# Will this change to a Trainium2 kernel pass its check?

The kernel runs 3 model parts in a row (gte, moonl, ernie) on the 8 cores of one Trainium2 chip. It is written with Tile and Bass and kept as a source tree under src/, which a build step joins into one file. The check builds it, runs it in the instruction-level simulator with the race detector on, and compares the outputs with a reference. The source before the change passes.

## The change

~~~diff
--- a/src/common/exchange.py
+++ b/src/common/exchange.py
@@ -1,12 +1,11 @@
 ALL = [list(range(8))]
-def send(tc, pieces, out):
-    with tc.collective(replica_groups=ALL, shared_outs=[out], sems=1) as cc:
-        total = 0
-        for dst, src, form, pattern in pieces:
-            total += cc.remote_dma_broadcast_einops(dst, src, remote_sem=cc.sems[0], **{form: pattern})
-        cc.wait_inc(cc.sems[0], total, acquire=[out])
-def gather(tc, out, mine):
-    send(tc, [(out, mine, "repeat", "R p f -> S p R f")], out)
-def scatter(tc, out, mine):
-    send(tc, [(out, mine, "rearrange", "R p S f -> S p R f")], out)
+def opened(tc, landing, sems):
+    return tc.collective(replica_groups=ALL, shared_outs=landing, sems=sems)
+def send(cc, sem, out, mine, form, pattern):
+    n = cc.remote_dma_broadcast_einops(out, mine, remote_sem=cc.sems[sem], **{form: pattern})
+    cc.wait_inc(cc.sems[sem], n, acquire=[out])
+def gather(cc, sem, out, mine):
+    send(cc, sem, out, mine, "repeat", "R p f -> S p R f")
+def scatter(cc, sem, out, mine):
+    send(cc, sem, out, mine, "rearrange", "R p S f -> S p R f")
 
--- a/src/ernie/load.py
+++ b/src/ernie/load.py
@@ -13,8 +13,10 @@
     nc.gpsimd.tensor_scalar(c.turn[:], c.ident[:], p.cols[:, 0:1], None, OP.mult)
     nc.gpsimd.tensor_tensor(c.turn[:], c.turn[:], p.turn_a[:], OP.add)
 def load_weights(nc, p, ins):
-    for w, name in ((p.wq, "q"), (p.wk, "k"), (p.wv, "v"), (p.wo, "o")):
+    for w, name in ((p.wq, "q"), (p.wk, "k"), (p.wv, "v")):
         nc.sync.dma_start(out=w[:], in_=ins["ernie_w_" + name][:].rearrange("(c p) n -> p c n", p=128))
+def load_mix_weights(nc, p, ins):
+    nc.sync.dma_start(out=p.wo[:], in_=ins["ernie_w_o"][:].rearrange("(c p) n -> p c n", p=128))
 def load_ffn_weights(nc, p, ins):
     for w, name in ((p.gate, "gate"), (p.up, "up"), (p.down, "down")):
         nc.sync.dma_start(out=w[:], in_=ins["ernie_w_" + name][:].rearrange("(c p) n -> p c n", p=128))
--- a/src/moonl/plan.py
+++ b/src/moonl/plan.py
@@ -11,18 +11,18 @@
     p.up = a.at("w1", 22016, "moonl_up", [128, 8, 352])
     p.down = a.at("w1", 27648, "moonl_down", [128, 3, 1024])
     p.wo = a.at("w0", 0, "moonl_wo", [128, 8, 1024])
-    p.cs = a.at("act", 35840, "moonl_cs", [128, 2, 4, 16])
-    p.cs8 = a.at("act", 36096, "moonl_cs8", [128, 2, 4, 128])
-    p.cos = a.at("act", 38144, "moonl_cos", [128, 512])
-    p.sin = a.at("act", 39168, "moonl_sin", [128, 512])
-    p.own_cs = a.at("act", 40192, "moonl_own_cs", [64, 2, 16])
-    p.own_cs4 = a.at("act", 40256, "moonl_own_cs4", [64, 2, 64])
-    p.own_cos = a.at("act", 40512, "moonl_own_cos", [64, 64])
-    p.own_sin = a.at("act", 40640, "moonl_own_sin", [64, 64])
+    p.cs = a.at("act", 38400, "moonl_cs", [128, 2, 4, 16])
+    p.cs8 = a.at("act", 38656, "moonl_cs8", [128, 2, 4, 128])
+    p.cos = a.at("act", 40704, "moonl_cos", [128, 512])
+    p.sin = a.at("act", 41728, "moonl_sin", [128, 512])
+    p.own_cs = a.at("act", 42752, "moonl_own_cs", [64, 2, 16])
+    p.own_cs4 = a.at("act", 42816, "moonl_own_cs4", [64, 2, 64])
+    p.own_cos = a.at("act", 43072, "moonl_own_cos", [64, 64])
+    p.own_sin = a.at("act", 43200, "moonl_own_sin", [64, 64])
     p.sq = a.at("act", 22336, "moonl_sq", [128, 8, 64])
     p.r = a.at("act", 23360, "moonl_r", [128, 64], F32)
     p.h = a.at("act", 23616, "moonl_h", [128, 8, 64])
-    p.lk = a.at("act", 24640, "moonl_lk", [128, 3, 64])
+    p.lk = a.at("act", 43328, "moonl_lk", [128, 3, 64])
     p.kt_own = [a.at("act", 25024 + 256 * i, f"moonl_kt_own{i}", [32, 64], F32) for i in range(2)]
     p.h_all = a.at("rx", 16384, "moonl_h_all", [128, 8, 512])
     p.lk_all = a.at("rx", 24576, "moonl_lk_all", [128, 3, 512])
--- a/src/schedule.py
+++ b/src/schedule.py
@@ -25,8 +25,12 @@
 def run(tc, ins, outs):
     nc = tc.nc
     a, s = Arena(nc), sems.alloc(tc)
-    c, g = consts.place(a), gte_plan.place(a)
-    y0_dram = nc.dram_tensor("y0_gathered", [8, 80, 768], BF)
+    c, g, m, e = consts.place(a), gte_plan.place(a), moonl_plan.place(a), ernie_plan.place(a)
+    y0_dram, y1_dram = nc.dram_tensor("y0_gathered", [8, 80, 768], BF), nc.dram_tensor("y1_gathered", [8, 64, 1024], BF)
+    landing = [t[:] for t in (*g.mix, g.x1_all, g.y_all, y0_dram, m.h_all, m.lk_all, m.mix, m.h2_all, m.y_all, y1_dram, e.x_all, e.z_all, e.y_all)]
+    with tc.manual_schedule(), exchange.opened(tc, landing, 14) as cc:
+        program(tc, nc, ins, outs, cc, a, s, c, g, m, e, y0_dram, y1_dram)
+def program(tc, nc, ins, outs, cc, a, s, c, g, m, e, y0_dram, y1_dram):
     pid = nc.sync.partition_id()
     gte_rows.run(tc, nc, c, g, a, s, ins, nc.vector.partition_id())
     consts.build(nc, c)
@@ -34,59 +38,57 @@
     gte_mix.load_weights(nc, g, ins)
     gte_ffn.load_weights(nc, g, ins)
     gte_project.run(tc, nc, c, g, a, s)
+    moonl_load.load_weights(nc, m, ins)
+    moonl_load.load_ffn_weights(nc, m, ins)
+    ernie_load.load_angles(nc, e, ins)
     consts.vector_columns(nc, c, a.bank_bf(7))
     gte_attend.run(nc, c, g, a)
-    exchange.send(tc, [(g.mix[i][:], g.mix_send[i][:], "rearrange", "R p S i -> S p R i") for i in range(1)], g.mix[0][:])
-    exchange.send(tc, [(g.mix[1][:], g.mix_send[1][:], "rearrange", "R p S i -> S p R i")], g.mix[1][:])
+    for i in range(2):
+        exchange.scatter(cc, i, g.mix[i][:], g.mix_send[i][:])
     gte_mix.run(nc, c, g, a)
-    exchange.gather(tc, g.x1_all[:], g.x1[:].rearrange("p m r -> p (m r)"))
+    exchange.gather(cc, 2, g.x1_all[:], g.x1[:].rearrange("p m r -> p (m r)"))
+    moonl_load.load_mix_weights(nc, m, ins)
+    moonl_load.load_angles(nc, m, ins, pid)
     gte_ffn.run(nc, g, a)
-    exchange.scatter(tc, g.y_all[:], g.y_send[:])
-    gte_finish.run(nc, c, g, a)
-    gte_finish.rows(nc, c, g, a)
-    exchange.send(tc, [(y0_dram[:], g.y0_rows[:], "repeat", "R p f -> S R p f")], y0_dram[:])
-    gte_finish.store(nc, y0_dram, outs[0])
-    m = moonl_plan.place(a)
-    y1_dram = nc.dram_tensor("y1_gathered", [8, 64, 1024], BF)
-    moonl_load.load_angles(nc, m, ins, pid)
-    moonl_load.load_weights(nc, m, ins)
-    moonl_load.load_mix_weights(nc, m, ins)
-    moonl_load.load_ffn_weights(nc, m, ins)
+    exchange.scatter(cc, 3, g.y_all[:], g.y_send[:])
     moonl_load.pack(nc, m)
     moonl_load.spread_angles(nc, m)
     moonl_load.turn_angles(nc, c, m, a)
     nc.gpsimd.memset(m.lk[:], 0.0)
+    gte_finish.run(nc, c, g, a)
     moonl_enter.normed(nc, c, m, a, g.y0)
-    exchange.gather(tc, m.h_all[:], m.h[:].rearrange("p k i -> p (k i)"))
+    exchange.gather(cc, 4, m.h_all[:], m.h[:].rearrange("p k i -> p (k i)"))
     moonl_enter.latents(nc, c, m, a)
-    exchange.send(tc, [(m.lk_all[:].rearrange("p k (r i) -> p k r i", r=8), m.lk[:], "repeat", "R p k i -> S p k R i")], m.lk_all[:])
-    moonl_project.run(nc, m, a)
-    moonl_attend.run(nc, c, m, a)
-    exchange.scatter(tc, m.mix[:], m.mix_send[:])
-    moonl_mix.run(nc, c, m, a, g.y0)
-    exchange.gather(tc, m.h2_all[:], m.h2[:].rearrange("p k i -> p (k i)"))
-    moonl_ffn.run(nc, m, a)
-    exchange.scatter(tc, m.y_all[:], m.y_send[:])
-    moonl_finish.run(nc, c, m, a)
-    moonl_finish.rows(nc, c, m, a)
-    exchange.send(tc, [(y1_dram[:], m.y1_rows[:], "repeat", "R p f -> S R p f")], y1_dram[:])
-    nc.sync.dma_start(out=outs[1][:].rearrange("(r p) f -> r p f", r=8), in_=y1_dram[:])
-    e = ernie_plan.place(a)
-    ernie_load.load_angles(nc, e, ins)
+    exchange.send(cc, 5, m.lk_all[:].rearrange("p k (r i) -> p k r i", r=8), m.lk[:], "repeat", "R p k i -> S p k R i")
+    gte_finish.rows(nc, c, g, a)
+    exchange.send(cc, 6, y0_dram[:], g.y0_rows[:], "repeat", "R p f -> S R p f")
     ernie_load.load_weights(nc, e, ins)
     ernie_load.load_ffn_weights(nc, e, ins)
+    moonl_project.run(nc, m, a)
+    ernie_load.load_mix_weights(nc, e, ins)
+    moonl_attend.run(nc, c, m, a)
+    exchange.scatter(cc, 7, m.mix[:], m.mix_send[:])
+    gte_finish.store(nc, y0_dram, outs[0])
     ernie_load.load_values(nc, e, ins)
     ernie_load.build_turn(nc, c, e, a.bank_bf(7))
+    moonl_mix.run(nc, c, m, a, g.y0)
+    exchange.gather(cc, 8, m.h2_all[:], m.h2[:].rearrange("p k i -> p (k i)"))
+    moonl_ffn.run(nc, m, a)
+    exchange.scatter(cc, 9, m.y_all[:], m.y_send[:])
     ernie_load.turn_keys(nc, c, e, a, ins)
+    moonl_finish.run(nc, c, m, a)
     ernie_enter.slices(nc, e, m.y1)
-    exchange.scatter(tc, e.x_all[:], e.x_send[:])
+    exchange.scatter(cc, 10, e.x_all[:], e.x_send[:])
+    moonl_finish.rows(nc, c, m, a)
     ernie_enter.normed(nc, c, e, a)
     ernie_enter.project(nc, c, e, a)
+    exchange.send(cc, 11, y1_dram[:], m.y1_rows[:], "repeat", "R p f -> S R p f")
     ernie_attend.run(nc, c, e, a)
     ernie_mix.part(nc, c, e, a)
-    exchange.gather(tc, e.z_all[:], e.z_part[:])
+    exchange.gather(cc, 12, e.z_all[:], e.z_part[:])
+    nc.sync.dma_start(out=outs[1][:].rearrange("(r p) f -> r p f", r=8), in_=y1_dram[:])
     ernie_mix.normed(nc, c, e, a)
     ernie_ffn.run(nc, e, a)
-    exchange.gather(tc, e.y_all[:], e.y_part[:])
+    exchange.gather(cc, 13, e.y_all[:], e.y_part[:])
     ernie_finish.run(nc, c, e, a, outs[2])
 
~~~

## Review

The change moves every exchange into one collective with 14 semaphores, places all plans up front, and shifts weight loads earlier under a manual schedule. How does the arena place a tile, and does it order two tiles that share bytes?

~~~text
$ cat -n src/common/arena.py | sed -n '1,28p'
1	from concourse import mybir
2	BF, F32 = mybir.dt.bfloat16, mybir.dt.float32
3	REGIONS = {
4	    "const": (0, 4096),
5	    "w0": (4096, 38912),
6	    "w1": (43008, 33792),
7	    "w2": (76800, 18432),
8	    "kv": (95232, 42240),
9	    "rx": (137472, 28928),
10	    "act": (166400, 45312),
11	}
12	SIZE = 211712
13	class Arena:
14	    def __init__(self, nc):
15	        slab = nc.alloc_sbuf_tensor("arena", [128, SIZE], mybir.dt.uint8)
16	        self.nc, self.base = nc, nc.lookup_mloc(slab).addr
17	        self.pair = [nc.alloc_psum_tensor(f"pair{i}", [128, 1024], F32) for i in range(4)]
18	    def at(self, region, offset, name, shape, dtype=BF):
19	        start, size = REGIONS[region]
20	        bytes_ = mybir.dt.size(dtype)
21	        for n in shape[1:]:
22	            bytes_ *= n
23	        assert offset % 32 == 0 and offset + bytes_ <= size, (region, name, offset, bytes_)
24	        return self.nc.alloc_sbuf_tensor_at(name, shape, dtype, offset=self.base + start + offset)
25	    def bank(self, i):
26	        return self.pair[i // 2][:, 512 * (i % 2) : 512 * (i % 2) + 512]
27	    def bank_bf(self, i):
28	        return self.bank(i).bitcast(BF)
~~~

The arena gives each tile a raw fixed address in a region; line 23 asserts a 32-byte aligned offset and an end within the region, so overlap is not prevented at lines 18-24. Which bytes of act, w0, w1, w2, kv and rx does the gte plan use?

~~~text
$ cat -n src/gte/plan.py | sed -n '1,47p'
1	from types import SimpleNamespace
2	from src.common.arena import BF, F32
3	def place(a):
4	    p = SimpleNamespace()
5	    p.wq = a.at("w0", 0, "gte_wq", [128, 6, 384])
6	    p.wk = a.at("w0", 4608, "gte_wk", [128, 6, 384])
7	    p.wv = a.at("w0", 9216, "gte_wv", [128, 6, 192])
8	    p.wo_a = a.at("w0", 11520, "gte_wo_a", [128, 4, 768])
9	    p.wo_b = a.at("w0", 17664, "gte_wo_b", [64, 4, 768])
10	    p.gate = a.at("w0", 23808, "gte_gate", [128, 6, 384])
11	    p.up = a.at("w0", 28416, "gte_up", [128, 6, 384])
12	    p.down = a.at("w0", 33024, "gte_down", [128, 3, 768])
13	    p.rows = a.at("kv", 0, "gte_rows", [128, 5, 768])
14	    p.cs = a.at("kv", 7680, "gte_cs", [128, 2, 5, 32])
15	    p.cs4 = a.at("kv", 8320, "gte_cs4", [128, 2, 5, 128])
16	    p.xt = a.at("kv", 10880, "gte_xt", [128, 6, 640])
17	    p.xq = a.at("kv", 18560, "gte_xq", [128, 6, 320])
18	    p.cst = a.at("kv", 22400, "gte_cst", [128, 2, 640])
19	    p.csq = a.at("kv", 24960, "gte_csq", [128, 2, 320])
20	    p.qt = a.at("kv", 26240, "gte_qt", [128, 2, 320])
21	    p.kt = a.at("kv", 27520, "gte_kt", [128, 2, 640])
22	    p.va = a.at("kv", 30080, "gte_va", [128, 5, 3, 128])
23	    p.t = [a.at("kv", 33920 + 1280 * i, f"gte_t{i}", [128, 320], F32) for i in range(4)]
24	    p.brow = a.at("kv", 39040, "gte_brow", [1, 2, 384])
25	    p.bv = a.at("kv", 40576, "gte_bv", [1, 192])
26	    p.bcol = a.at("kv", 40960, "gte_bcol", [128, 6], F32)
27	    p.xown = a.at("kv", 40992, "gte_xown", [128, 6, 80])
28	    p.pt = [a.at("act", 3200 * i, f"gte_pt{i}", [128, 5, 320]) for i in range(3)]
29	    p.diag = [a.at("act", 17792 + 640 * i, f"gte_diag{i}", [128, 320]) for i in range(3)]
30	    p.negm = a.at("act", 19712, "gte_negm", [128, 16], F32)
31	    p.rec = a.at("act", 19776, "gte_rec", [64, 320], F32)
32	    p.mix_send = [a.at("act", 21056, "gte_mix_send0", [128, 8, 40]), a.at("act", 21696, "gte_mix_send1", [64, 8, 40])]
33	    p.mix = [a.at("rx", 27648, "gte_mix0", [128, 8, 40]), a.at("rx", 28288, "gte_mix1", [64, 8, 40])]
34	    p.zb = a.at("act", 22336, "gte_zb", [128, 6, 80])
35	    p.c = a.at("act", 23296, "gte_c", [128, 6, 80], F32)
36	    p.sq = a.at("act", 25216, "gte_sq", [128, 6, 80])
37	    p.r = a.at("act", 26176, "gte_r", [128, 80], F32)
38	    p.n = a.at("act", 26496, "gte_n", [128, 6, 80], F32)
39	    p.x1 = a.at("act", 28416, "gte_x1", [128, 6, 80])
40	    p.y0 = a.at("act", 29376, "gte_y0", [128, 6, 80])
41	    p.y0_rows = a.at("act", 30336, "gte_y0_rows", [80, 768])
42	    p.x1_all = a.at("rx", 0, "gte_x1_all", [128, 8, 480])
43	    p.act = [a.at("act", 31872 + 1280 * i, f"gte_act{i}", [128, 320], F32) for i in range(2)]
44	    p.hid = a.at("act", 34432, "gte_hid", [128, 3, 640])
45	    p.y_send = a.at("act", 0, "gte_y_send", [128, 8, 480])
46	    p.y_all = a.at("rx", 8192, "gte_y_all", [128, 8, 480])
47	    return p
~~~

Which bytes does the moonl plan take, before the change moves its angle tiles and moonl_lk?

~~~text
$ cat -n src/moonl/plan.py | sed -n '1,48p'
1	from types import SimpleNamespace
2	from src.common.arena import BF, F32
3	def place(a):
4	    p = SimpleNamespace()
5	    p.wq = a.at("w1", 0, "moonl_wq", [128, 8, 192])
6	    p.wq4 = a.at("w1", 3072, "moonl_wq4", [128, 8, 256])
7	    p.wkv = a.at("w1", 7168, "moonl_wkv", [128, 8, 320])
8	    p.lift = a.at("w1", 12288, "moonl_lift", [128, 2, 256])
9	    p.lift4 = a.at("w1", 13312, "moonl_lift4", [128, 2, 256])
10	    p.gate = a.at("w1", 16384, "moonl_gate", [128, 8, 352])
11	    p.up = a.at("w1", 22016, "moonl_up", [128, 8, 352])
12	    p.down = a.at("w1", 27648, "moonl_down", [128, 3, 1024])
13	    p.wo = a.at("w0", 0, "moonl_wo", [128, 8, 1024])
14	    p.cs = a.at("act", 35840, "moonl_cs", [128, 2, 4, 16])
15	    p.cs8 = a.at("act", 36096, "moonl_cs8", [128, 2, 4, 128])
16	    p.cos = a.at("act", 38144, "moonl_cos", [128, 512])
17	    p.sin = a.at("act", 39168, "moonl_sin", [128, 512])
18	    p.own_cs = a.at("act", 40192, "moonl_own_cs", [64, 2, 16])
19	    p.own_cs4 = a.at("act", 40256, "moonl_own_cs4", [64, 2, 64])
20	    p.own_cos = a.at("act", 40512, "moonl_own_cos", [64, 64])
21	    p.own_sin = a.at("act", 40640, "moonl_own_sin", [64, 64])
22	    p.sq = a.at("act", 22336, "moonl_sq", [128, 8, 64])
23	    p.r = a.at("act", 23360, "moonl_r", [128, 64], F32)
24	    p.h = a.at("act", 23616, "moonl_h", [128, 8, 64])
25	    p.lk = a.at("act", 24640, "moonl_lk", [128, 3, 64])
26	    p.kt_own = [a.at("act", 25024 + 256 * i, f"moonl_kt_own{i}", [32, 64], F32) for i in range(2)]
27	    p.h_all = a.at("rx", 16384, "moonl_h_all", [128, 8, 512])
28	    p.lk_all = a.at("rx", 24576, "moonl_lk_all", [128, 3, 512])
29	    p.qt = [a.at("act", 1024 * h, f"moonl_qt{h}", [96, 512]) for h in range(2)]
30	    p.kt = [a.at("act", 2048 + 1024 * h, f"moonl_kt{h}", [96, 512]) for h in range(2)]
31	    p.t = [a.at("act", 4096 + 2048 * i, f"moonl_t{i}", [64, 512], F32) for i in range(2)]
32	    p.va = a.at("act", 8192, "moonl_va", [128, 4, 2, 128])
33	    p.pt = [a.at("act", 10240 + 2560 * h, f"moonl_pt{h}", [128, 1280]) for h in range(2)]
34	    p.diag = [a.at("act", 15360 + 1024 * h, f"moonl_diag{h}", [128, 512]) for h in range(2)]
35	    p.negm = a.at("act", 17408, "moonl_negm", [128, 8], F32)
36	    p.rec = a.at("act", 17440, "moonl_rec", [64, 512], F32)
37	    p.mix_send = a.at("act", 19488, "moonl_mix_send", [128, 8, 64])
38	    p.mix = a.at("rx", 27648, "moonl_mix", [128, 8, 64])
39	    p.z = a.at("act", 25536, "moonl_z", [128, 8, 64], F32)
40	    p.h2 = a.at("act", 27584, "moonl_h2", [128, 8, 64])
41	    p.h2_all = a.at("rx", 0, "moonl_h2_all", [128, 8, 512])
42	    p.act = [a.at("act", 28608 + 2048 * i, f"moonl_act{i}", [128, 512], F32) for i in range(2)]
43	    p.hid = a.at("act", 32704, "moonl_hid", [128, 3, 512])
44	    p.y_send = a.at("act", 0, "moonl_y_send", [128, 8, 512])
45	    p.y_all = a.at("rx", 8192, "moonl_y_all", [128, 8, 512])
46	    p.y1 = a.at("act", 20512, "moonl_y1", [128, 8, 64])
47	    p.y1_rows = a.at("act", 40768, "moonl_y1_rows", [64, 1024])
48	    return p
~~~

Which bytes does the ernie plan take, now that it is placed up front and its loads move earlier?

~~~text
$ cat -n src/ernie/plan.py | sed -n '1,46p'
1	from types import SimpleNamespace
2	from src.common.arena import BF, F32
3	def place(a):
4	    p = SimpleNamespace()
5	    p.wq = a.at("w0", 16384, "ernie_wq", [128, 8, 1024])
6	    p.wk = a.at("w0", 32768, "ernie_wk", [128, 8, 128])
7	    p.wv = a.at("w0", 34816, "ernie_wv", [128, 8, 128])
8	    p.wo = a.at("w1", 0, "ernie_wo", [128, 8, 1024])
9	    p.gate = a.at("w2", 0, "ernie_gate", [128, 8, 384])
10	    p.up = a.at("w2", 6144, "ernie_up", [128, 8, 384])
11	    p.down = a.at("w2", 12288, "ernie_down", [128, 3, 1024])
12	    p.v = a.at("kv", 0, "ernie_v", [128, 6, 11, 128])
13	    p.kt = a.at("kv", 16896, "ernie_kt", [128, 6, 1408])
14	    p.k = [a.at("kv", 33792 + 2816 * i, f"ernie_k{i}", [128, 11, 128]) for i in range(3)]
15	    p.x_send = a.at("act", 8192, "ernie_x_send", [128, 8, 48])
16	    p.x_all = a.at("rx", 16384, "ernie_x_all", [128, 8, 48])
17	    p.sq = a.at("act", 8960, "ernie_sq", [128, 8, 24])
18	    p.r = a.at("act", 9344, "ernie_r", [128, 24], F32)
19	    p.h = a.at("act", 9440, "ernie_h", [128, 8, 6])
20	    p.qk = a.at("act", 9536, "ernie_qk", [128, 54])
21	    p.qkr = a.at("act", 9664, "ernie_qkr", [128, 54])
22	    p.vn = a.at("act", 9792, "ernie_vn", [128, 6], F32)
23	    p.top = a.at("act", 9824, "ernie_top", [128, 48])
24	    p.negm = a.at("act", 9920, "ernie_negm", [48, 1], F32)
25	    p.diag = a.at("act", 9952, "ernie_diag", [48, 48])
26	    p.pt = a.at("act", 10048, "ernie_pt", [128, 6, 11, 8])
27	    p.pn = a.at("act", 11104, "ernie_pn", [128, 48], F32)
28	    p.tot = a.at("act", 11296, "ernie_tot", [128, 48], F32)
29	    p.o = a.at("act", 11488, "ernie_o", [128, 48], F32)
30	    p.mix = a.at("act", 11680, "ernie_mix", [128, 48])
31	    p.z_part = a.at("act", 11776, "ernie_z_part", [128, 48], F32)
32	    p.z_all = a.at("rx", 17408, "ernie_z_all", [128, 8, 48], F32)
33	    p.z = a.at("act", 11968, "ernie_z", [128, 8, 24], F32)
34	    p.h2 = a.at("act", 12736, "ernie_h2", [128, 8, 24])
35	    p.act = a.at("act", 13120, "ernie_act", [128, 72], F32)
36	    p.hid = a.at("act", 13408, "ernie_hid", [128, 3, 24])
37	    p.y_part = a.at("act", 13568, "ernie_y_part", [128, 192], F32)
38	    p.y_all = a.at("rx", 19456, "ernie_y_all", [128, 8, 192], F32)
39	    p.y = a.at("act", 14336, "ernie_y", [128, 192], F32)
40	    p.y2 = a.at("act", 15104, "ernie_y2", [128, 8, 24])
41	    p.y2_rows = a.at("act", 42816, "ernie_y2_rows", [24, 1024])
42	    p.cs = a.at("const", 2720, "ernie_cs", [2, 64])
43	    p.cs2 = a.at("const", 2848, "ernie_cs2", [2, 128])
44	    p.cols = a.at("const", 3104, "ernie_cols", [128, 2], F32)
45	    p.turn_a = a.at("const", 3136, "ernie_turn_a", [128, 128])
46	    return p
~~~

The plans showed rx overlaps between gte, moonl and ernie landing tiles, act overlaps of the moved moonl angle tiles with moonl_y1_rows, and w0, w1 and kv reuse by earlier loads. Where do lib/ and its stubs define the collective, wait_inc and manual_schedule?

~~~text
$ grep -rnE 'def (collective|wait_inc|manual_schedule|tile_critical|remote_dma_broadcast_einops|alloc_semaphore|__enter__|__exit__|release)\b|class .*Collective' lib/concourse
(library or docs, not printed)
~~~

The search pointed to lib/concourse/tile.py lines 603, 727 and 952 and to lib/concourse/tile_rust.pyi lines 667, 734 and 849. What does tile.py say of the collective context?

~~~text
$ cat -n lib/concourse/tile.py | sed -n '600,679p'
(library or docs, not printed)
~~~

Lines 603-679 say that a collective's ready signal and transfers go out on Pool, that a token keeps them and the wait markers in program order there, and that Tile tracks sends without local_sem on a few completion semaphores. What do the pages in docs say of manual_schedule and of tensors placed at one address?

~~~text
$ grep -rnE 'manual_schedule|alloc_sbuf_tensor_at|done=|take_collective_slots|ring of collective' docs
(library or docs, not printed)
~~~

The hits in docs/trainium-docs/programming-models/02-tile.md at lines 118-194 cover critical sections, aliases and manual order. What do lines 144-200 require of aliases and of engine order?

~~~text
$ cat -n docs/trainium-docs/programming-models/02-tile.md | sed -n '133,206p'
(library or docs, not printed)
~~~

Line 154 of 02-tile.md calls two tensors aliases if alloc_sbuf_tensor_at put them on shared bytes under different names (not if the kernel builds its own SBTensorHandle); outside a critical section's body with done= and at its edges, Tile orders their accesses as if they overlapped in one tensor. Line 184 says that in a manual_schedule region the listed engines, or all if none is listed, issue in written order. Which lines in moonl use the w1 tiles wq, wq4, wkv, lift and lift4, the moved angle tiles and lk?

~~~text
$ grep -rnE 'p\.(wq4?|wkv|lift4?|cs8?|cos|sin|own_[a-z0-9]+|lk|lk_all|h_all|kt_own)\b|c\.turn|\.wq|\.wkv|\.lift' src/moonl
src/moonl/project.py:4:    h = p.h_all[:].rearrange("p r (k i) -> p r k i", k=8)
src/moonl/project.py:8:            nc.tensor.matmul(out, p.wq4[:, k, 128 * m : 128 * m + 128], h[:, :, k, :], start=k == 0, stop=k == 7)
src/moonl/project.py:11:    nc.vector.tensor_tensor(p.t[0][:], turned[0:64], p.cos[0:64, :], OP.mult)
src/moonl/project.py:12:    nc.vector.tensor_tensor(p.t[1][:], turned[64:128], p.sin[64:128, :], OP.mult)
src/moonl/project.py:17:    lat = p.lk_all
src/moonl/project.py:20:        nc.tensor.matmul(out, p.lift4[:, k, 0:128], lat[:, k, :], start=k == 0, stop=k == 1)
src/moonl/project.py:28:            nc.tensor.matmul(bank[:, j, :], p.lk_all[:, k, 128 * j : 128 * j + 128], p.lift4[:, k, 128:256], start=k == 0, stop=k == 1)
src/moonl/plan.py:5:    p.wq = a.at("w1", 0, "moonl_wq", [128, 8, 192])
src/moonl/plan.py:6:    p.wq4 = a.at("w1", 3072, "moonl_wq4", [128, 8, 256])
src/moonl/plan.py:7:    p.wkv = a.at("w1", 7168, "moonl_wkv", [128, 8, 320])
src/moonl/plan.py:8:    p.lift = a.at("w1", 12288, "moonl_lift", [128, 2, 256])
src/moonl/plan.py:9:    p.lift4 = a.at("w1", 13312, "moonl_lift4", [128, 2, 256])
src/moonl/plan.py:14:    p.cs = a.at("act", 35840, "moonl_cs", [128, 2, 4, 16])
src/moonl/plan.py:15:    p.cs8 = a.at("act", 36096, "moonl_cs8", [128, 2, 4, 128])
src/moonl/plan.py:16:    p.cos = a.at("act", 38144, "moonl_cos", [128, 512])
src/moonl/plan.py:17:    p.sin = a.at("act", 39168, "moonl_sin", [128, 512])
src/moonl/plan.py:18:    p.own_cs = a.at("act", 40192, "moonl_own_cs", [64, 2, 16])
src/moonl/plan.py:19:    p.own_cs4 = a.at("act", 40256, "moonl_own_cs4", [64, 2, 64])
src/moonl/plan.py:20:    p.own_cos = a.at("act", 40512, "moonl_own_cos", [64, 64])
src/moonl/plan.py:21:    p.own_sin = a.at("act", 40640, "moonl_own_sin", [64, 64])
src/moonl/plan.py:25:    p.lk = a.at("act", 24640, "moonl_lk", [128, 3, 64])
src/moonl/plan.py:26:    p.kt_own = [a.at("act", 25024 + 256 * i, f"moonl_kt_own{i}", [32, 64], F32) for i in range(2)]
src/moonl/plan.py:27:    p.h_all = a.at("rx", 16384, "moonl_h_all", [128, 8, 512])
src/moonl/plan.py:28:    p.lk_all = a.at("rx", 24576, "moonl_lk_all", [128, 3, 512])
src/moonl/enter.py:17:            nc.tensor.matmul(down[0 : hi - lo, m, :], p.wkv[:, k, lo:hi], p.h[:, k, :], start=k == 0, stop=k == 7)
src/moonl/enter.py:20:    norm.rms_apply(nc, down, consts.columns(c, "moonl_g_c"), p.r[:], p.lk, (0, 1))
src/moonl/enter.py:21:    nc.vector.tensor_tensor(p.kt_own[0][:], down[0:32, 2, :], p.own_cos[0:32, :], OP.mult)
src/moonl/enter.py:22:    nc.vector.tensor_tensor(p.kt_own[1][:], down[32:64, 2, :], p.own_sin[32:64, :], OP.mult)
src/moonl/enter.py:23:    nc.vector.tensor_tensor(p.lk[0:32, 2, :], p.kt_own[0][:], p.kt_own[1][:], OP.add)
src/moonl/load.py:5:        nc.sync.dma_start(out=p.cs[:, i], in_=ins[name][:].rearrange("(t p) e -> p t e", p=128))
src/moonl/load.py:6:        nc.sync.dma_start(out=p.own_cs[:, i, :], in_=ins[name][bass.ds(pid * 64, 64), :])
src/moonl/load.py:9:    nc.sync.dma_start(out=p.wkv[:, :, 0:288], in_=by_rows("moonl_w_kv"))
src/moonl/load.py:10:    nc.sync.dma_start(out=p.wq[:], in_=by_rows("moonl_w_q"))
src/moonl/load.py:11:    nc.sync.dma_start(out=p.lift[:], in_=by_rows("moonl_w_lift"))
src/moonl/load.py:21:    q = p.wq[:].rearrange("p c (h e) -> p c h e", h=2)
src/moonl/load.py:22:    nc.gpsimd.tensor_copy(p.wq4[:, :, 0:128].rearrange("p c (h e) -> p c h e", h=2), q[:, :, :, 0:64])
src/moonl/load.py:23:    nc.gpsimd.tensor_copy(p.wq4[:, :, 128:192].rearrange("p c (h e) -> p c h e", h=2), q[:, :, :, 64:96])
src/moonl/load.py:25:        out = p.wq4[:, :, 192:256].rearrange("p c (h s e) -> p c h s e", h=2, s=2)[:, :, :, side, :]
src/moonl/load.py:27:        nc.gpsimd.tensor_copy(p.wkv[:, :, 288 + 16 * side : 304 + 16 * side], p.wkv[:, :, 272 - 16 * side : 288 - 16 * side])
src/moonl/load.py:28:    lift = p.lift[:].rearrange("p c (h s e) -> p c h s e", h=2, s=2)
(45 lines in all)
~~~

The 40 printed lines put lift4 and wq4 in project.py and wkv in enter.py, but five matches were cut, so the list is not complete. ernie_wo now loads over those bytes before attention: does src/moonl/attend.py read any w1 tile, or lk_all?

~~~text
$ cat -n src/moonl/attend.py | sed -n '1,34p'
1	from concourse import mybir
2	from src.moonl.config import SCALE
3	OP, ACT, AX = mybir.AluOpType, mybir.ActivationFunctionType, mybir.AxisListType
4	START = (0, 512, 896, 1152)
5	def row_max(nc, c, p, a, h):
6	    for i in range(4):
7	        s, tile = a.bank(4 + i % 2), slice(128 * i, 128 * i + 128)
8	        nc.tensor.matmul(s[:, 0 : 128 * i + 128], p.qt[h][:, tile], p.kt[h][:, 0 : 128 * i + 128], start=True, stop=False)
9	        nc.tensor.matmul(s[:, tile], c.ident[:], c.mask[:], start=False, stop=True)
10	        m = p.negm[:, 4 * h + i : 4 * h + i + 1]
11	        nc.vector.tensor_reduce(m, s[:, 0 : 128 * i + 128], AX.X, OP.max, negate=True)
12	        nc.gpsimd.tensor_scalar(p.diag[h][:, tile], c.ident[:], m, None, OP.mult)
13	def weights(nc, c, p, a, h):
14	    for j in range(4):
15	        n = 512 - 128 * j
16	        s = a.bank(6 + j % 2)[:, 0:n]
17	        nc.tensor.matmul(s, p.kt[h][:, 128 * j : 128 * j + 128], p.qt[h][:, 128 * j : 512], start=True, stop=False)
18	        nc.tensor.matmul(s, c.ones[:], p.diag[h][:, 128 * j : 512], start=False, stop=False)
19	        nc.tensor.matmul(s[:, 0:128], c.ident[:], c.mask_t[:], start=False, stop=True)
20	        nc.scalar.activation(p.pt[h][:, START[j] : START[j] + n], s, ACT.Exp, scale=SCALE)
21	def mix(nc, p, a, h):
22	    o = a.bank(h)
23	    for j in range(4):
24	        n = 512 - 128 * j
25	        nc.tensor.matmul(o[:, 128 * j : 512], p.va[:, j, h, :], p.pt[h][:, START[j] : START[j] + n], start=j == 0, stop=j == 3)
26	    nc.vector.reciprocal(p.rec[:], o[64:128])
27	    out = p.mix_send[64 * h : 64 * h + 64].rearrange("p s i -> p (s i)")
28	    nc.vector.tensor_tensor(out, o[0:64], p.rec[:], OP.mult)
29	def run(nc, c, p, a):
30	    for h in range(2):
31	        row_max(nc, c, p, a, h)
32	    for h in range(2):
33	        weights(nc, c, p, a, h)
34	        mix(nc, p, a, h)
~~~

src/moonl/attend.py reads no w1 tile and no rx tile. gte_finish.run now follows the moonl angle work, and rows follows the latents exchange. Which act bytes do these two functions of src/gte/finish.py write and read, and which residual do they need?

~~~text
$ cat -n src/gte/finish.py | sed -n '1,18p'
1	from src.common import consts, norm
2	from src.gte.mix import scratch
3	def run(nc, c, p, a):
4	    flat = a.bank(0)[:, 0:480]
5	    for r in range(8):
6	        nc.tensor.matmul(flat, c.ident[:], p.y_all[:, r, :], start=r == 0, stop=False)
7	    nc.tensor.matmul(flat, c.ident[:], p.x1[:].rearrange("p m r -> p (m r)"), start=False, stop=True)
8	    z = flat.rearrange("p (m r) -> p m r", m=6)
9	    stat = [a.bank(1)[:, 0:80], a.bank(2)[:, 0:80]]
10	    norm.layer_norm(nc, c, z, scratch(p), consts.columns(c, "gte_g_m"), consts.columns(c, "gte_b_m"), c.eps_gte[:], stat, p.y0[:])
11	def rows(nc, c, p, a):
12	    bank = a.bank_bf(3)
13	    for m in range(6):
14	        nc.tensor.transpose(bank[0:80, 128 * m : 128 * m + 128], p.y0[:, m, :], c.ident[:])
15	    nc.vector.tensor_copy(p.y0_rows[:], bank[0:80, 0:768])
16	def store(nc, gathered, out):
17	    nc.sync.dma_start(out=out[128:640, :].rearrange("(s i) d -> s i d", s=8), in_=gathered[:, 0:64, :])
18	    nc.sync.dma_start(out=out[0:128, :].rearrange("(s i) d -> s i d", s=8), in_=gathered[:, 64:80, :])
~~~

rows reads gte_y0 into bank 3 and gte_y0_rows. moonl_wo now loads over w0 bytes 0 to 16384 after gte_mix, and rx tiles are reused without new ready signals. Where in src/gte are wq, wk, wv, wo_a, x1_all, mix, y_all and xown read?

~~~text
$ grep -rnE 'p\.(wq|wk|wv|wo_a|wo_b|x1_all|mix|y_all|xown|hid|y_send)\b' src/gte
src/gte/mix.py:5:    nc.sync.dma_start(out=p.wo_a[:], in_=by_group[0:128])
src/gte/mix.py:6:    nc.sync.dma_start(out=p.wo_b[:], in_=by_group[128:192])
src/gte/mix.py:11:    nc.tensor.matmul(a.bank(2)[:, 0:480], c.ident[:], p.xown[:].rearrange("p k i -> p (k i)"), start=True, stop=False, skip_group_check=True)
src/gte/mix.py:15:            nc.tensor.matmul(z[:, m, :], p.wo_a[:, g, cols], p.mix[0][:, 2 * g : 2 * g + 2, :], start=False, stop=False, skip_group_check=True)
src/gte/mix.py:16:            nc.tensor.matmul(z[:, m, :], p.wo_b[:, g, cols], p.mix[1][:, 2 * g : 2 * g + 2, :], start=False, stop=g == 3, skip_group_check=True)
src/gte/project.py:7:        w, x = (p.wk, p.xt) if what == "k" else (p.wq, p.xq)
src/gte/project.py:20:            nc.tensor.matmul(out, p.xt[:, k, 128 * j : 128 * j + 128], p.wv[:, k, :], start=k == 0 and j % 2 == 0, stop=False, skip_group_check=True)
src/gte/project.py:56:        done[(s.pe[0], 9)] = whole(p.wk, p.wq, p.xt, p.xq, *a.pair)
src/gte/project.py:57:        done[(s.pe[1], 5)] = whole(p.wv, p.xt, p.bv, c.ones, *a.pair)
src/gte/rows.py:9:    w = [(p.wk[:, :, 0:192], stream.by_rows(ins["gte_w_k"][:])), (p.wq[:, :, 0:192], stream.by_rows(ins["gte_w_q"][:]))]
src/gte/rows.py:11:    last = [(p.bv[:], ins["gte_b_v"][:].unsqueeze(0)), (p.wv[:], stream.by_rows(ins["gte_w_v"][:]))]
src/gte/rows.py:14:TENSORS = lambda p: [p.rows] * 5 + [p.cs] * 2 + [p.wk, p.wq, p.brow, p.brow, p.bv, p.wv]
src/gte/rows.py:62:    packed, cols, order = s.dve[1], a.bank(7), ((BIAS, p.brow[:]), (WK, p.wk[:]), (WQ, p.wq[:]))
src/gte/rows.py:81:    nc.vector.tensor_copy(p.xown[:], p.xt[:, :, bass.ds(80 * pid, 80)]).then_inc(s.dve[1], 1)
src/gte/rows.py:99:        done[(s.dve[1], 16)] = whole(p.wk, p.wq, p.brow, p.bcol, p.xq, p.csq, p.xown, p.xt, p.cst, *a.pair)
src/gte/plan.py:5:    p.wq = a.at("w0", 0, "gte_wq", [128, 6, 384])
src/gte/plan.py:6:    p.wk = a.at("w0", 4608, "gte_wk", [128, 6, 384])
src/gte/plan.py:7:    p.wv = a.at("w0", 9216, "gte_wv", [128, 6, 192])
src/gte/plan.py:8:    p.wo_a = a.at("w0", 11520, "gte_wo_a", [128, 4, 768])
src/gte/plan.py:9:    p.wo_b = a.at("w0", 17664, "gte_wo_b", [64, 4, 768])
src/gte/plan.py:27:    p.xown = a.at("kv", 40992, "gte_xown", [128, 6, 80])
src/gte/plan.py:33:    p.mix = [a.at("rx", 27648, "gte_mix0", [128, 8, 40]), a.at("rx", 28288, "gte_mix1", [64, 8, 40])]
src/gte/plan.py:42:    p.x1_all = a.at("rx", 0, "gte_x1_all", [128, 8, 480])
src/gte/plan.py:44:    p.hid = a.at("act", 34432, "gte_hid", [128, 3, 640])
src/gte/plan.py:45:    p.y_send = a.at("act", 0, "gte_y_send", [128, 8, 480])
src/gte/plan.py:46:    p.y_all = a.at("rx", 8192, "gte_y_all", [128, 8, 480])
src/gte/finish.py:6:        nc.tensor.matmul(flat, c.ident[:], p.y_all[:, r, :], start=r == 0, stop=False)
src/gte/ffn.py:8:    x = p.x1_all[:].rearrange("p r (k i) -> p r k i", k=6)
src/gte/ffn.py:16:            nc.vector.tensor_tensor(p.hid[:, f, 320 * n : 320 * n + 320], p.act[n][:], up, OP.mult)
src/gte/ffn.py:17:    y = p.y_send[:].rearrange("p s (m i) -> p s m i", m=6)
src/gte/ffn.py:22:                nc.tensor.matmul(out, p.down[:, f, 128 * m : 128 * m + 128], p.hid[:, f, 320 * n : 320 * n + 320], start=f == 0, stop=f == 2)
~~~

The last lines showed moonl_wo's w0 bytes read for gte only up to gte/mix.py line 15. The slot limit and a possible check on overlapping shared_outs were not read and stay open. Does the changed kernel pass?

## Verdict

1. The change opens one collective with 14 slots in place of one per exchange, fixes written order per engine, and moves loads and moonl angles earlier.
2. Landing reuse: each collective's ready signal guarded it; now data chains do. moonl_mix (slot 7) over gte_mix follows slot 2 from every core. h2_all (8) over x1_all follows y_send (3). moonl_y_all (9) over gte_y_all follows gte_finish, whose y0 feeds slot 4. x_all, z_all and ernie_y_all over h_all and lk_all follow slot 7, since project.py feeds attend.
3. Counts: each slot serves one send and one wait.
4. act: gte_hid ends at 34432+3840=38272, below moonl_cs at 38400. moonl_lk at 43328 clears gte_c. moonl_y1_rows meets moonl_cos, last read in project.py, before it is written. y0_rows, 30336 to 31872, meets moonl_act only later; they are aliases by line 154 of 02-tile.md, with the conditions given above.
5. Weights: moonl_wo follows gte/mix.py line 15; ernie_wo follows lift4's reads in project.py; attend.py reads no w1.
6. Queues: each send needs earlier written work, so no cycle appears.
7. Open: the slot limit and any overlap check on shared_outs are unread and could get the change refused. Landing reuse weighs most and comes out ordered. A pass is likely.

Forecast: passes.

## The check

~~~text
tile_stack_gte_moonl_ernie.py: 34 modules, 1037 lines
Relative error of output 0 in the simulator: 3.593e-03
Relative error of output 1 in the simulator: 6.306e-03
Relative error of output 2 in the simulator: 8.143e-03
1 passed
~~~

## What the pass rests on

The check printed one pass, with relative errors up to 8.143e-03, so the review's answer held; the pass does not show why. The safety likely rests on landing tiles in rx being reused only after another exchange. Does the check fail when moonl_h_all is laid over gte_y_all, where that gap is missing?

With one ready signal for 14 exchanges, the reuse of landing bytes reviewed above is ordered where a later exchange, on which the new send depends, proves that every core has finished reading. moonl_h_all at rx 16384 lies apart from gte_y_all at 8192. Laid over it, a core may send slot 4 as soon as its own gte_finish.run and normed end, while a peer still reads gte_y_all at line 6 of src/gte/finish.py. Slot 3 proves that the peer sent, not that it read. The race detector should report the remote write against that read.

~~~diff
--- a/src/moonl/plan.py
+++ b/src/moonl/plan.py
@@ -24,7 +24,7 @@
     p.h = a.at("act", 23616, "moonl_h", [128, 8, 64])
     p.lk = a.at("act", 43328, "moonl_lk", [128, 3, 64])
     p.kt_own = [a.at("act", 25024 + 256 * i, f"moonl_kt_own{i}", [32, 64], F32) for i in range(2)]
-    p.h_all = a.at("rx", 16384, "moonl_h_all", [128, 8, 512])
+    p.h_all = a.at("rx", 8192, "moonl_h_all", [128, 8, 512])
     p.lk_all = a.at("rx", 24576, "moonl_lk_all", [128, 3, 512])
     p.qt = [a.at("act", 1024 * h, f"moonl_qt{h}", [96, 512]) for h in range(2)]
     p.kt = [a.at("act", 2048 + 1024 * h, f"moonl_kt{h}", [96, 512]) for h in range(2)]
~~~

Likely a data race: the detector should name a remote write of moonl_h_all from another core and the tensor-engine read of gte_y_all in gte_finish.run, line 6, as two accesses that nothing orders.

~~~text
tile_stack_gte_moonl_ernie.py: 34 modules, 1037 lines
E   concourse.bass_interp.WorkerRaceCondition: Worker process crashed during simulation: 1 (exit code 1), 2 (exit code 1), 3 (exit code 1), 5 (exit code 1), 6 (exit code 1), 7 (exit code 1), 8 (exit code 1)
E   Worker 1 raised bass_rust.RaceCondition: Multi-core race on timed_kernel/moonl_h_all_182: prior op issued by core 0, current op issued by core 6 (detected on core 0)
E   WRITE(timed_kernel/moonl_h_all_182) without proper synchronization with prior op READ(timed_kernel/gte_y_all_158) which is core 0 PE instruction #635, but this WRITE is only synchronized with core 0 PE instructions through #601.
E   Prior Instruction I-969 :  PE Matmult out=[dt.float32@pair0_set:[[1024, 128], [1, 480]]] in=[dt.bfloat16@timed_kernel/gte_y_all_158_set+2880:[[3840, 128], [1, 480]], dt.bfloat16@timed_kernel/ident_94_set:[[128, 128], [1, 128]]] start_tensor_calc=False stop_tensor_calc=False tile_size=(128, 128) tile_position=(0, 0) ldweights=False  layer=timed_kernel
E   Current Instruction I-1016 :  PL RemoteDMABroadcastHostgenTriggerAnt wait:S[DVE_88]>=63 out=[dt.bfloat16@timed_kernel/moonl_h_all_182_set:[[4096, 128], [1, 4096]]] in=[dt.bfloat16@timed_kernel/moonl_h_178_set:[[512, 128], [1, 512]]] contiguous_bytes=1024 remote_sem=128 remote_sem_name=collective_4_88 local_sem_update=SyncUpdate(sync_type='semaphore', id=151, ant_name='DMAHOSTGEN1_88', update_mode='sem-add-imm', update_value=16, update_reg=None) src_stride_d=0 src_stride_i=262144 src_stride_j=0 dst_stride_s=1024 dst_stride_i=262144 dst_stride_j=0 dim_i=128 dim_j=1 dst_shared=False cce=0 cce_dtype=0 replica_group_size=8 port_peer_only=False  layer=timed_kernel
E   Prior READ AP: PhysicalAccessPattern(ap=[[3840, 128], [1, 480]], offset=2880, dtype=dt.bfloat16, dynamic_ap_info=None, memref='timed_kernel/gte_y_all_158', memsetref='timed_kernel/gte_y_all_158_set', shape_register=None, bass_ap=None)
E   Current WRITE AP: PhysicalAccessPattern(ap=[[4096, 128], [1, 512]], offset=3072, dtype=dt.bfloat16, dynamic_ap_info=None, memref='timed_kernel/moonl_h_all_182', memsetref='timed_kernel/moonl_h_all_182_set', shape_register=None, bass_ap=None)
E   Shadow view of prior READ:792
E   Shadow view of current WRITE:902
E   Prior Instruction Traceback:
E     File "test_sim_stack_gte_moonl_ernie.py", line 1161, in test_tile_stack_gte_moonl_ernie
E       _rtest()
E     File "test_sim_stack_gte_moonl_ernie.py", line 867, in test_tile_stack_gte_moonl_ernie
E       _ret = tile_stack_gte_moonl_ernie_kernel(tc, ins, outs)
E     File "src/main.py:8, in tile_stack_gte_moonl_ernie_kernel
E       schedule__run(tc, ins, outs)
E     File "src/schedule.py:32, in schedule__run
E       schedule__program(tc, nc, ins, outs, cc, a, s, c, g, m, e, y0_dram, y1_dram)
E     File "src/schedule.py:58, in schedule__program
E       gte_finish__run(nc, c, g, a)
E     File "src/gte/finish.py:6, in gte_finish__run
E       nc.tensor.matmul(flat, c.ident[:], p.y_all[:, r, :], start=r == 0, stop=False)
E   Current Instruction Traceback:
E     File "test_sim_stack_gte_moonl_ernie.py", line 1161, in test_tile_stack_gte_moonl_ernie
E       _rtest()
E     File "test_sim_stack_gte_moonl_ernie.py", line 867, in test_tile_stack_gte_moonl_ernie
E       _ret = tile_stack_gte_moonl_ernie_kernel(tc, ins, outs)
E     File "src/main.py:8, in tile_stack_gte_moonl_ernie_kernel
E       schedule__run(tc, ins, outs)
E     File "src/schedule.py:32, in schedule__run
E       schedule__program(tc, nc, ins, outs, cc, a, s, c, g, m, e, y0_dram, y1_dram)
E     File "src/schedule.py:60, in schedule__program
E       common_exchange__gather(cc, 4, m.h_all[:], m.h[:].rearrange("p k i -> p (k i)"))
E     File "src/common/exchange.py:8, in common_exchange__gather
E       common_exchange__send(cc, sem, out, mine, "repeat", "R p f -> S p R f")
E     File "src/common/exchange.py:5, in common_exchange__send
E       n = cc.remote_dma_broadcast_einops(out, mine, remote_sem=cc.sems[sem], **{form: pattern})
E     File "concourse/tile.py", line 989, in remote_dma_broadcast_einops
E     File "concourse/bass.py", line 830, in remote_dma_broadcast_einops
E   (The other workers' errors are in this exception's `raised`, and on stderr.)
1 failed
~~~

## Why

The changed src/schedule.py opens one collective for 14 exchanges, and slot 4, which lands in moonl_h_all, is the first exchange written after gte_finish.run reads gte_y_all: none between them tells a sender that its peers have read. In the passing version moonl_h_all starts at rx 16384, past gte_y_all (8192, 7680 bytes). Laid at 8192, it raised RaceCondition: core 6's slot 4 write met core 0's read at src/gte/finish.py line 6, PE instruction 635, though synchronized with core 0's PE only through 601. The runs bear out this placement; they do not isolate the other reused landing bytes, the moved loads or the angle tiles.

To carry away: the versions that passed kept moonl_h_all on bytes apart from gte_y_all, and the one that shared them under the single collective raced.

Read before the verdict: src/common/arena.py:1-28, src/gte/plan.py:1-47, src/moonl/plan.py:1-48, src/ernie/plan.py:1-46, lib/concourse/tile.py:600-679, docs/trainium-docs/programming-models/02-tile.md:133-206, src/moonl/attend.py:1-34, src/gte/finish.py:1-18.
